# Will this change to a Trainium2 kernel pass its check?

The kernel runs 3 model parts in a row (gptneo, yuan, nllbd) on the 8 cores of one Trainium2 chip. It is written with Tile and Bass and kept as a source tree under src/, which a build step joins into one file. The check builds it, runs it in the instruction-level simulator with the race detector on, and compares the outputs with a reference. The source before the change passes.

## The change

~~~diff
--- a/src/common/bias.py
+++ b/src/common/bias.py
@@ -1,4 +1,5 @@
 def make(k):
+    k.pool.wait_ge(k.sem["qkv_pe"], 3)
     k.pool.tensor_copy(
         k.at["pick"][:, :, :], k.at["ident"][0:8, 0:8].unsqueeze(2).broadcast_to([8, 8, 128])
     ).then_inc(k.sem["pick"], 1)
--- a/src/gptneo/finish.py
+++ b/src/gptneo/finish.py
@@ -10,28 +10,27 @@
     for r in range(8):
         mm = k.pe.matmul(acc, at["perm"][:, :], at["parts"][:, r, :], start=False, stop=r == 7)
     mm.then_inc(sem["sum_pe"], 1)
-    k.act.wait_ge(sem["sum_pe"], 1)
-    k.act.activation(at["y0"][:, :], acc, ACT.Copy).then_inc(sem["sum_act"], 1)
-    k.act.wait_ge(sem["sum_act"], 1)
+    k.dve.wait_ge(sem["sum_pe"], 1)
+    k.dve.tensor_copy(at["y0"][:, :], acc).then_inc(sem["sum_dve"], 1)
+    k.act.wait_ge(sem["sum_dve"], 1)
     k.act.activation(
         at["y0sq"][:, :], at["y0"][:, :], ACT.Square, accum_out=at["msg0"][:, 128:129]
     ).then_inc(sem["sum_act"], 1)
-    k.pe.wait_ge(sem["sum_act"], 1)
+    k.pe.wait_ge(sem["sum_dve"], 1)
     for i in range(2):
         k.pe.transpose(
             k.bank16(5)[:, i * 128 : i * 128 + 128], at["y0"][:, i::2], at["ident"][:, :]
         ).then_inc(sem["sum_pe"], 1)
     k.dve.wait_ge(sem["small"], 16 * SMALL)
     k.dve.tensor_copy(at["g_next32"][:, :], at["g_next"][:, :]).then_inc(sem["sum_dve"], 1)
-    k.dve.wait_ge(sem["sum_dve"], 1)
+    k.dve.wait_ge(sem["sum_dve"], 2)
     k.dve.wait_ge(sem["sum_pe"], 3)
     for i in range(2):
         k.dve.tensor_scalar(
             at["msg0"][:, i * 64 : i * 64 + 64].bitcast(BF16), k.bank16(5)[:, i * 128 : i * 128 + 128],
             at["g_next32"][:, i : i + 1], None, op0=OP.mult,
         ).then_inc(sem["sum_dve"], 1)
-    k.pool.wait_ge(sem["sum_act"], 2)
-    k.pool.wait_ge(sem["sum_dve"], 3)
+    k.pool.wait_ge(sem["sum_act"], 1)
+    k.pool.wait_ge(sem["sum_dve"], 4)
     exchange.gather(k, at["msgs0"][:, :, :], at["msg0"][:, :], "got_y0t")
-    exchange.gather(k, at["y0_all"][:, :, :], at["y0"][:, :], "got_y0")
 
--- a/src/nllbd/load.py
+++ b/src/nllbd/load.py
@@ -17,11 +17,12 @@
     return out + [(k.at[n][:, :, :], tiles(k, n), None) for n in ("w_ck", "w_cv")]
 def loads(k):
     out = [(k.at["w_att"][:, i, :, :], tiles(k, n), ("sc_pe", 2)) for i, n in enumerate(("w_q", "w_k", "w_v", "w_cq"))]
+    quiet = ("got_y1", 16)
     for i, n in enumerate(("w_o", "w_co")):
         src = k.ins[f"nllbd_{n}"][:, :].rearrange("(t p) n -> p t n", p=128)
-        out += [(k.at["w_out"][:, i, t, :], src[:, t, :], None) for t in range(8)]
+        out += [(k.at["w_out"][:, i, t, :], src[:, t, :], quiet) for t in range(8)]
     up = tiles(k, "w_up")
-    out += [(k.at["w_up3"][:, t : t + 2, :], up[:, t : t + 2, :], None) for t in (0, 2, 4, 6)]
+    out += [(k.at["w_up3"][:, t : t + 2, :], up[:, t : t + 2, :], ("got_mix3", 16)) for t in (0, 2, 4, 6)]
     down = k.ins["nllbd_w_down"][:, :].rearrange("(t p) n -> p t n", p=128)
     return out + [(k.at["w_down3"][:, t, :], down[:, t, :], None) for t in range(4)]
 
--- a/src/nllbd/memory.py
+++ b/src/nllbd/memory.py
@@ -8,14 +8,15 @@
         k.pe.wait_ge(sem[f"ring{i % RING}"], LOAD * (i // RING + 1))
     k.pe.wait_ge(sem["small3"], 16 * SMALL)
     k.pe.wait_ge(sem["pick"], 1)
-    k.pe.wait_ge(sem["kt_act"], 16)
-    k.pe.wait_ge(sem["kt_dve"], 16)
+    k.pe.wait_ge(sem["soft_act0"], 2)
+    k.pe.wait_ge(sem["soft_act1"], 2)
+    k.pe.wait_ge(sem["soft_dve0"], 8)
     for a in range(3):
         if a == 2:
             k.pe.wait_ge(sem["mem_act"], 1)
-        pe.transposes(k, 6 + a % 2, [at["mem"][:, a, t::8] for t in range(8)]).then_inc(sem["mem_pe"], 1)
+        pe.transposes(k, a % 2, [at["mem"][:, a, t::8] for t in range(8)]).then_inc(sem["mem_pe"], 1)
         out = at["memt"][:, :, a * 128 : a * 128 + 128]
-        tile = k.bank16(6 + a % 2).rearrange("p (t n) -> p t n", t=8)
+        tile = k.bank16(a % 2).rearrange("p (t n) -> p t n", t=8)
         if a % 2:
             k.dve.wait_ge(sem["mem_pe"], a + 1)
             k.dve.tensor_copy(out, tile).then_inc(sem["mem_dve"], 1)
@@ -25,7 +26,7 @@
     k.pe.wait_ge(sem["mem_act"], 2)
     k.pe.wait_ge(sem["mem_dve"], 1)
     everything = slice(0, 128)
-    keys = k.bank[5][:, 0:384]
+    keys = k.bank[4][:, 0:384]
     pe.chain(k, keys, [(at["w_ck"][:, t, :], at["memt"][:, t, :]) for t in range(8)], stop=False, skip_group_check=True)
     for a in range(3):
         row = bias.along_partitions(k, at["own3"], 4, everything)
@@ -34,12 +35,12 @@
     for a in range(3):
         pairs = [(at["memt"][:, t, a * 128 : a * 128 + 128], at["w_cv"][:, t, :]) for t in range(8)]
         pairs.append(bias.along_columns(k, at["own3"], 5, everything))
-        mm = pe.chain(k, k.bank[7][:, a * 128 : a * 128 + 128], pairs)
+        mm = pe.chain(k, k.bank[5][:, a * 128 : a * 128 + 128], pairs)
     mm.then_inc(sem["mem_pe"], 1)
     k.act.wait_ge(sem["mem_pe"], 4)
     k.act.activation(at["kct"][:, :], keys, ACT.Copy).then_inc(sem["mem_act"], 1)
     k.dve.wait_ge(sem["mem_pe"], 5)
-    k.dve.tensor_copy(at["vc"][:, :], k.bank[7][:, 0:384]).then_inc(sem["mem_dve"], 1)
+    k.dve.tensor_copy(at["vc"][:, :], k.bank[5][:, 0:384]).then_inc(sem["mem_dve"], 1)
     k.dve.wait_ge(sem["small3"], 16 * SMALL)
     k.dve.tensor_copy(at["gb3f"][:, :, :], at["gb3"][:, :, :]).then_inc(sem["mem_dve"], 1)
 
--- a/src/schedule.py
+++ b/src/schedule.py
@@ -17,30 +17,32 @@
 def gptneo_layer(k):
     stream.batch(k, "rows", load.rows(k), k.act)
     stream.batch(k, "small", load.small(k), k.act)
-    stream.batch(k, "cos", yuan_load.small(k), k.act)
-    stream.batch(k, "small3", nllbd_load.small(k), k.act)
     loads = load.loads(k) + yuan_load.projections(k) + yuan_load.keys(k) + nllbd_load.memory(k)
     stream.feed(k, 0, loads + yuan_load.values(k) + nllbd_load.loads(k))
     consts.make(k)
     norm.emit(k)
+    stream.batch(k, "cos", yuan_load.small(k), k.pool)
+    stream.batch(k, "small3", nllbd_load.small(k), k.pool)
     consts.later(k)
     up.emit(k)
     down.emit(k)
-    keys.emit(k, 0, 8)
     finish.emit(k)
 def yuan_layer(k):
-    keys.emit(k, 8, 16)
     project.emit(k)
     rotate.emit(k)
-    keys.emit(k, 16, 32)
-    k.pool.wait_ge(k.sem["qkv_pe"], 3)
     bias.make(k)
     consts.causal(k, nllbd.NEG)
-    scores.emit(k, 0)
-    scores.emit(k, 1)
+    stream.batch(k, "w_o", yuan_load.w_o(k), k.pool)
+    exchange.gather(k, k.at["y0_all"][:, :, :], k.at["y0"][:, :], "got_y0")
+    for n in range(34):
+        if n < 32:
+            keys.emit(k, n)
+        if n >= 2:
+            scores.emit(k, n - 2)
+        if n == 20:
+            soft.emit(k, 0)
+    soft.emit(k, 1)
     memory.emit(k)
-    soft.emit(k, 0)
-    soft.emit(k, 1)
     for h in range(2):
         values.emit(k, h)
     output.emit(k)
--- a/src/yuan/keys.py
+++ b/src/yuan/keys.py
@@ -1,19 +1,18 @@
 from src.common import pe
 from src.common.names import ACT, LOAD, RING
-from src.yuan import config, load
-def emit(k, first, last):
-    at, sem = k.at, k.sem
-    for n in range(first, last):
-        i = config.KEY_LOADS + n
-        k.pe.wait_ge(sem[f"ring{i % RING}"], LOAD * (i // RING + 1))
-        k.pe.wait_ge(sem["kt_dve" if n % 2 else "kt_act"], n // 2)
-        tiles = [at["kv"][:, n, r * 128 : r * 128 + 128] for r in range(8)]
-        pe.transposes(k, 6 + n % 2, tiles).then_inc(sem["kt_pe"], 1)
-        if n % 2:
-            k.dve.wait_ge(sem["kt_pe"], n + 1)
-            k.dve.tensor_copy(at["kt"][:, n, :], k.bank16(7)).then_inc(sem["kt_dve"], 1)
-        else:
-            k.act.wait_ge(sem["kt_pe"], n + 1)
-            k.act.activation(at["kt"][:, n, :], k.bank16(6), ACT.Copy).then_inc(sem["kt_act"], 1)
-            load.w_o(k, n // 2)
+from src.yuan import config
+def emit(k, n):
+    at, sem, i = k.at, k.sem, config.KEY_LOADS + n
+    k.pe.wait_ge(sem[f"ring{i % RING}"], LOAD * (i // RING + 1))
+    k.pe.wait_ge(sem["kt_dve" if n % 2 else "kt_act"], n // 2)
+    tiles = [at["kv"][:, n, r * 128 : r * 128 + 128] for r in range(8)]
+    pe.transposes(k, 6 + n % 2, tiles).then_inc(sem["kt_pe"], 1)
+    out = at["kt"][:, n, :].rearrange("p (f r c) -> p f r c", f=8, r=8)
+    tile = k.bank16(6 + n % 2).rearrange("p (r c f) -> p f r c", f=8, r=8)
+    if n % 2:
+        k.dve.wait_ge(sem["kt_pe"], n + 1)
+        k.dve.tensor_copy(out, tile).then_inc(sem["kt_dve"], 1)
+    else:
+        k.act.wait_ge(sem["kt_pe"], n + 1)
+        k.act.activation(out, tile, ACT.Copy).then_inc(sem["kt_act"], 1)
 
--- a/src/yuan/load.py
+++ b/src/yuan/load.py
@@ -19,6 +19,7 @@
         (k.at["cos"][:, 64:128], k.ins["yuan_cos"][0:1, :].partition_broadcast(128)),
         (k.at["sin"][:, :], k.ins["yuan_sin"][0:1, :].partition_broadcast(128)),
     ]
-def w_o(k, t):
-    k.act.dma_start(k.at["w_o"][:, t, :], k.ins["yuan_w_o"][t * 128 : t * 128 + 128, :]).then_inc(k.sem["w_o"], 16)
+def w_o(k):
+    src = k.ins["yuan_w_o"][:, :].rearrange("(t p) n -> p t n", p=128)
+    return [(k.at["w_o"][:, t : t + 4, :], src[:, t : t + 4, :]) for t in (0, 4, 8, 12)]
 
--- a/src/yuan/output.py
+++ b/src/yuan/output.py
@@ -4,7 +4,7 @@
     at, sem = k.at, k.sem
     k.pool.wait_ge(sem["mix_act"], 2)
     exchange.gather(k, at["mixes"][:, :, :], at["mixt"][:, :], "got_mix")
-    k.pe.wait_ge(sem["w_o"], 16 * 16)
+    k.pe.wait_ge(sem["w_o"], 16 * 4)
     k.pe.wait_ge(sem["qkv_act"], 1)
     acc = k.bank[4][:, 0:256]
     k.pe.matmul(acc, at["unperm"][:, :], at["y0"][:, :], start=True, stop=False)
--- a/src/yuan/scores.py
+++ b/src/yuan/scores.py
@@ -1,16 +1,17 @@
 from src.yuan import rotate
-def emit(k, h):
-    at, sem = k.at, k.sem
-    k.pe.wait_ge(sem["rot_dve"], rotate.SPREAD)
-    k.pe.wait_ge(sem["kt_act"], 8 * h + 8)
-    k.pe.wait_ge(sem["kt_dve"], 8 * h + 8)
-    for m in range(32):
-        block = at["kt"][:, 16 * h + m // 2, :].rearrange("p (r c) -> p r c", r=8)
+def emit(k, n):
+    at, sem, h, g = k.at, k.sem, n // 16, n % 16
+    if n == 0:
+        k.pe.wait_ge(sem["rot_dve"], rotate.SPREAD)
+    k.pe.wait_ge(sem["kt_dve" if n % 2 else "kt_act"], n // 2 + 1)
+    for m in (2 * g, 2 * g + 1):
         for j in range(4):
+            f = 2 * j + m % 2
             mm = k.pe.matmul(
-                k.bank[h][32 * j : 32 * j + 32, 0:128].rearrange("p (r c) -> p r c", r=8),
-                at["spread"][:, 4 * h + j, m * 32 : m * 32 + 32], block[:, :, 2 * j + m % 2 :: 8],
+                k.bank[h][32 * j : 32 * j + 32, 0:128],
+                at["spread"][:, 4 * h + j, m * 32 : m * 32 + 32], at["kt"][:, n, f * 128 : f * 128 + 128],
                 start=m == 0, stop=m == 31, tile_position=(0, 32 * j),
             )
-    mm.then_inc(sem["sc_pe"], 1)
+    if g == 15:
+        mm.then_inc(sem["sc_pe"], 1)
 
~~~

## Review

The diff moves the PSUM banks of src/nllbd/memory.py from 6 and 7 to 0 and 1 for transposes, from 5 to 4 for keys and from 7 to 5 for values. Which lines of src/ address a PSUM bank, and which of them name banks 0, 1, 4 and 5 by a literal number?

~~~text
$ grep -rnE 'bank(16)?[\[(]' src
src/gptneo/down.py:13:                k.bank[n][:, :], at["hidt"][:, j, :], at["w_down"][:, j, n * 512 : n * 512 + 512],
src/gptneo/down.py:22:            k.act.activation(out, k.bank[n][:, :], ACT.Copy).then_inc(sem["down_act"], 1)
src/gptneo/down.py:25:            k.dve.tensor_copy(out, k.bank[n][:, :]).then_inc(sem["down_dve"], 1)
src/gptneo/norm.py:13:    k.pe.transpose(k.bank16(4)[:, 0:32], at["gb_rows"][:, :], at["ident"][0:32, 0:32]).then_inc(sem["n1_pe"], 1)
src/gptneo/norm.py:15:    k.dve.tensor_copy(at["gb"][:, :], k.bank16(4)[:, 0:32]).then_inc(sem["n1_dve"], 1)
src/gptneo/norm.py:20:            k.bank16(t // 4)[:, t % 4 * 128 : t % 4 * 128 + 128], at["h"][:, t * 128 : t * 128 + 128], at["ident"][:, :]
src/gptneo/norm.py:30:            out, tile = at["ht"][:, t, :], k.bank16(q)[:, t % 4 * 128 : t % 4 * 128 + 128]
src/gptneo/up.py:15:                k.bank[4 + j // 4][:, j % 4 * 128 : j % 4 * 128 + 128],
src/gptneo/up.py:22:            k.bank[4 + j // 4][:, j % 4 * 128 : j % 4 * 128 + 128],
src/gptneo/up.py:31:            at["hidt"][:, 4 * half : 4 * half + 4, :], k.bank[4 + half][:, :].rearrange("p (j n) -> p j n", j=4),
src/gptneo/finish.py:6:    acc = k.bank[4][:, 0:256]
src/gptneo/finish.py:22:            k.bank16(5)[:, i * 128 : i * 128 + 128], at["y0"][:, i::2], at["ident"][:, :]
src/gptneo/finish.py:30:            at["msg0"][:, i * 64 : i * 64 + 64].bitcast(BF16), k.bank16(5)[:, i * 128 : i * 128 + 128],
src/nllbd/norm.py:19:        out, tile = at["ht3"][:, t, :], k.bank16(6 + t // 4)[:, t % 4 * 128 : t % 4 * 128 + 128]
src/nllbd/mlp.py:12:                k.bank[0][:, j * 128 : j * 128 + 128], at["w_up3"][:, t, j * 128 : j * 128 + 128], at["ht3"][:, t, :],
src/nllbd/mlp.py:17:            k, k.bank[0][:, j * 128 : j * 128 + 128], [bias.along_partitions(k, at["up3"], j, slice(0, 128))],
src/nllbd/mlp.py:22:    k.act.activation(at["hidt3"][:, :], k.bank[0][:, :], ACT.Relu).then_inc(sem["mlp_act"], 1)
src/nllbd/mlp.py:28:        pe.chain(k, k.bank[2 + n][:, :], pairs).then_inc(sem["mlp_pe"], 1)
src/nllbd/mlp.py:31:    k.act.activation(part[:, 0:512], k.bank[2][:, :], ACT.Copy).then_inc(sem["mlp_act"], 1)
src/nllbd/mlp.py:33:    k.dve.tensor_copy(part[:, 512:1024], k.bank[3][:, :]).then_inc(sem["mlp_dve"], 1)
src/nllbd/project.py:7:    out = k.bank[0][:, place * 128 : place * 128 + 128]
src/nllbd/project.py:20:    pe.chain(k, k.bank[1][:, 0:128], pairs).then_inc(sem["proj_pe"], 1)
src/nllbd/project.py:22:    k.act.activation(at["qkt"][:, :], k.bank[0][:, 0:256], ACT.Copy).then_inc(sem["proj_act"], 1)
src/nllbd/project.py:24:    k.dve.tensor_copy(at["v3"][:, :], k.bank[1][:, 0:128]).then_inc(sem["proj_dve"], 1)
src/nllbd/project.py:28:    k.act.activation(k.at["qct"][:, :], k.bank[0][:, 0:128], ACT.Copy).then_inc(k.sem["proj_act"], 1)
src/nllbd/merge.py:10:        pe.chain(k, k.bank[4 + n][:, :], pairs, stop=False)
src/nllbd/merge.py:17:            mm = pe.chain(k, k.bank[4 + n][:, :], [pair], start=False, stop=t == 7)
src/nllbd/merge.py:24:            k.act.activation(out[:, cols], k.bank[4][:, :], ACT.Copy).then_inc(sem["merge"], 1)
src/nllbd/merge.py:27:            k.dve.tensor_copy(out[:, cols], k.bank[5][:, :]).then_inc(sem["merge"], 1)
src/nllbd/merge.py:30:            k.dve.tensor_tensor(out[:, cols], k.bank[4 + n][:, :], x[:, cols], OP.add).then_inc(sem["merge"], 1)
src/nllbd/memory.py:18:        tile = k.bank16(6 + a % 2).rearrange("p (t n) -> p t n", t=8)
src/nllbd/memory.py:28:    keys = k.bank[5][:, 0:384]
src/nllbd/memory.py:37:        mm = pe.chain(k, k.bank[7][:, a * 128 : a * 128 + 128], pairs)
src/nllbd/memory.py:42:    k.dve.tensor_copy(at["vc"][:, :], k.bank[7][:, 0:384]).then_inc(sem["mem_dve"], 1)
src/nllbd/finish.py:11:    acc = k.bank[1][:, 0:128]
src/nllbd/attend.py:10:        mm = pe.chain(k, k.bank[2 + h][:, 0:keys], [(qt[rows, :], kt[rows, :])], stop=u == 1, tile_position=(64 * h, 0))
src/nllbd/attend.py:12:            mm = pe.chain(k, k.bank[2 + h][:, 0:keys], [(at["ident"][:, :], at["causal"][:, :])], start=False)
src/nllbd/attend.py:17:        scores = k.bank[2 + h][:, 0:keys]
src/nllbd/attend.py:32:        k.act.activation(at["pt3"][:, h, 0:keys], k.bank16(4 + h)[:, 0:keys], ACT.Copy).then_inc(a, 1)
src/nllbd/attend.py:36:        pe.chain(k, k.bank[1][64 * h : 64 * h + 64, 0:128], pairs, tile_position=(0, 64 * h)).then_inc(sem["at_pe"], 1)
(63 lines in all)
~~~

The list printed 40 of 63 lines: outside src/yuan, banks 4 and 5 also serve src/nllbd/merge.py and bank 1 serves src/nllbd/project.py. The src/yuan lines are not among them. The new waits in memory.py name soft_act0, soft_act1 and soft_dve0; which instructions of src/yuan/soft.py raise these, and which banks do they read or fill at the counts 2, 2 and 8?

~~~text
$ cat -n src/yuan/soft.py | sed -n '1,60p'
1	from src.common import softmax
2	from src.common.names import ACT, OP
3	from src.yuan import config, rotate
4	def emit(k, h):
5	    at, sem, d, a = k.at, k.sem, k.sem[f"soft_dve{h}"], k.sem[f"soft_act{h}"]
6	    new, shift, tot = at["s_new"][:, h : h + 1], at["shift"][:, h : h + 1], at["tot"][:, h : h + 1]
7	    p8, scale = at[f"p{h}"], config.SCALE
8	    scores = k.bank[h][:, 0:128]
9	    k.dve.wait_ge(sem["sc_pe"], h + 1)
10	    k.dve.wait_ge(sem["rot_dve"], rotate.SCORE)
11	    k.dve.reduce_max(shift, scores, axis=k.x_axis).then_inc(d, 1)
12	    k.dve.wait_ge(d, 1)
13	    k.dve.tensor_scalar(shift, shift, new, -scale, op0=OP.max, op1=OP.mult).then_inc(d, 1)
14	    k.act.wait_ge(d, 2)
15	    softmax.exp(k, p8[:, :, :], scores.unsqueeze(2).broadcast_to([128, 128, 8]), shift, scale, at["sum"][:, h : h + 1], a)
16	    k.act.activation(at["p_new"][:, h : h + 1], new, ACT.Exp, bias=shift, scale=scale).then_inc(a, 1)
17	    k.dve.wait_ge(a, 2)
18	    k.dve.tensor_scalar(
19	        tot, at["sum"][:, h : h + 1], 0.125, at["p_new"][:, h : h + 1], op0=OP.mult, op1=OP.add
20	    ).then_inc(d, 1)
21	    k.dve.wait_ge(d, 3)
22	    k.dve.reciprocal(tot, tot).then_inc(d, 1)
23	    k.dve.wait_ge(d, 4)
24	    k.dve.tensor_scalar(at[f"inv{h}"][:, :], at["ident"][:, :], tot, None, op0=OP.mult).then_inc(d, 1)
25	    k.dve.tensor_scalar(
26	        at[f"diag{h}"][:, :], at["unperm"][:, :], at["p_new"][:, h : h + 1], tot,
27	        op0=OP.mult, op1=OP.mult,
28	    ).then_inc(d, 1)
29	    k.pe.wait_ge(d, 5)
30	    for r in range(8):
31	        mm = k.pe.matmul(
32	            k.bank[4 + 2 * h + r // 4][:, r % 4 * 128 : r % 4 * 128 + 128],
33	            p8[:, r * 16 : r * 16 + 16, :].rearrange("p a b -> p (a b)"), at[f"inv{h}"][:, :],
34	        )
35	        if r % 4 == 3:
36	            mm.then_inc(sem["pt_pe"], 1)
37	    k.dve.wait_ge(sem["mask"], 2)
38	    for half in range(2):
39	        k.dve.wait_ge(sem["pt_pe"], 2 * h + half + 1)
40	        k.dve.tensor_tensor(
41	            at[f"pd{h}"][:, 4 * half : 4 * half + 4, :], k.bank[4 + 2 * h + half][:, :].rearrange("p (r c) -> p r c", r=4),
42	            at["mask"][:, :].unsqueeze(1).broadcast_to([128, 4, 128]), OP.mult,
43	        ).then_inc(d, 1)
~~~

Soft part h fills banks 4+2h and 5+2h at line 32; soft_act0 and soft_act1 at 2 follow the exponentials of banks 0 and 1 if line 15 adds one, and soft_dve0 at 8 follows the second product at line 41. The diff shows output.py starting bank 4 with wait w_o and qkv_act; which waits stand between that matmul and memory.py's copy of keys?

~~~text
$ cat -n src/yuan/output.py | sed -n '1,50p'
1	from src.common import exchange
2	from src.common.names import ACT
3	def emit(k):
4	    at, sem = k.at, k.sem
5	    k.pool.wait_ge(sem["mix_act"], 2)
6	    exchange.gather(k, at["mixes"][:, :, :], at["mixt"][:, :], "got_mix")
7	    k.pe.wait_ge(sem["w_o"], 16 * 16)
8	    k.pe.wait_ge(sem["qkv_act"], 1)
9	    acc = k.bank[4][:, 0:256]
10	    k.pe.matmul(acc, at["unperm"][:, :], at["y0"][:, :], start=True, stop=False)
11	    k.pe.wait_ge(sem["got_mix"], exchange.ALL)
12	    for t in range(16):
13	        mm = k.pe.matmul(
14	            acc, at["mixes"][:, t // 2, t % 2 * 128 : t % 2 * 128 + 128], at["w_o"][:, t, :], start=False, stop=t == 15
15	        )
16	    mm.then_inc(sem["o_pe"], 1)
17	    k.act.wait_ge(sem["o_pe"], 1)
18	    k.act.activation(at["y1"][:, :], acc, ACT.Copy).then_inc(sem["o_act"], 1)
19	    k.pool.wait_ge(sem["o_act"], 1)
20	    exchange.gather(k, at["y1_all"][:, :, :], at["y1"][:, :], "got_y1")
~~~

In output.py the matmul at line 10 opens bank 4 after waits at lines 7 and 8 only; the got_mix wait at line 11 stands behind it. schedule.py in the diff puts values.emit between memory.emit and output.emit. Which waits does values.emit place on the PE, and which banks does it use, so that the ACT copy of bank 4 may be ordered?

~~~text
$ cat -n src/yuan/values.py | sed -n '1,50p'
1	from src.common.names import ACT, LOAD, RING
2	from src.yuan import config
3	def emit(k, h):
4	    at, sem = k.at, k.sem
5	    bank = k.bank[2 + h]
6	    k.pe.wait_ge(sem["qkv_act"], 1)
7	    k.pe.wait_ge(sem[f"soft_dve{h}"], 6)
8	    k.pe.matmul(
9	        bank[:, 0:128], at["v16"][:, h * 128 : h * 128 + 128], at[f"diag{h}"][:, :], start=True, stop=False,
10	        skip_group_check=True,
11	    )
12	    k.pe.wait_ge(sem[f"soft_dve{h}"], 8)
13	    for g in range(16):
14	        i = config.VALUE_LOADS + 16 * h + g
15	        k.pe.wait_ge(sem[f"ring{i % RING}"], LOAD * (i // RING + 1))
16	        for r in range(8):
17	            weights = at[f"pd{h}"][:, r, :].rearrange("p (j g i) -> p j g i", j=4, i=2)
18	            mm = k.pe.matmul(
19	                bank[:, 8 * g : 8 * g + 8].rearrange("p (j i) -> p j i", i=2),
20	                at["kv"][:, 16 * h + g, r * 128 : r * 128 + 128], weights[:, :, g, :],
21	                start=False, stop=g == 15 and r == 7, skip_group_check=True,
22	            )
23	    mm.then_inc(sem["pv_pe"], 1)
24	    k.act.wait_ge(sem["pv_pe"], h + 1)
25	    k.act.activation(at["mixt"][:, h * 128 : h * 128 + 128], bank[:, 0:128], ACT.Copy).then_inc(sem["mix_act"], 1)
~~~

In values.py the PE waits are qkv_act, soft_dve0 or soft_dve1 and ring semaphores; the part written is bank 2+h. None names mem_act, so bank 4 between memory.py's ACT copy and output.py line 10 hangs on the ring loads of values. Does src/yuan/load.py, which the diff touches and schedule.py feeds, gate values or keys loads on a semaphore that follows that copy?

~~~text
$ cat -n src/yuan/load.py | sed -n '1,40p'
1	def block(past, n):
2	    head = past[:, n // 16, :, :].rearrange("(g f) (p r) e -> g p f (r e)", f=8, r=8)
3	    return head[n % 16, :, :, :]
4	def projections(k):
5	    out = []
6	    for c, n in enumerate("qkv"):
7	        src = k.ins[f"yuan_w_{n}"][:, :].rearrange("(r p i) n -> p r (i n)", p=128, i=2)
8	        out += [(k.at["w_qkv"][:, c, r : r + 2, :], src[:, r : r + 2, :], None) for r in (0, 2, 4, 6)]
9	    return out
10	def keys(k):
11	    past = k.ins["yuan_k_past"][:, :, :, :]
12	    return [(k.at["kv"][:, n, :], block(past, n), ("up_pe", 2) if n < 16 else ("down_pe", 4)) for n in range(32)]
13	def values(k):
14	    past = k.ins["yuan_v_past"][:, :, :, :]
15	    return [(k.at["kv"][:, n, :], block(past, n), ("kt_pe", n + 1)) for n in range(32)]
16	def small(k):
17	    return [
18	        (k.at["cos"][:, 0:64], k.ins["yuan_cos"][0:1, :].partition_broadcast(128)),
19	        (k.at["cos"][:, 64:128], k.ins["yuan_cos"][0:1, :].partition_broadcast(128)),
20	        (k.at["sin"][:, :], k.ins["yuan_sin"][0:1, :].partition_broadcast(128)),
21	    ]
22	def w_o(k, t):
23	    k.act.dma_start(k.at["w_o"][:, t, :], k.ins["yuan_w_o"][t * 128 : t * 128 + 128, :]).then_inc(k.sem["w_o"], 16)
~~~

The values loads at lines 13-15 are gated by kt_pe only, keys by up_pe or down_pe, so these gates bring no order after the ACT copy of bank 4; that hazard stays open on the feed. How does src/common/stream.py, likely the home of the stream calls in schedule.py, issue feed and batch: on which engine, with which ring waits and which increment per load, so that w_o at 16*4 is also decided?

~~~text
$ cat -n src/common/stream.py | sed -n '1,50p'
1	from src.common.names import LOAD, RING
2	AHEAD = 6
3	def feed(k, first, loads):
4	    for i, (dst, src, gate) in enumerate(loads, first):
5	        if gate:
6	            k.sp.wait_ge(k.sem[gate[0]], gate[1])
7	        if i >= AHEAD:
8	            k.sp.wait_ge(k.sem[f"ring{(i - AHEAD) % RING}"], LOAD * ((i - AHEAD) // RING + 1))
9	        k.sp.dma_start(dst, src).then_inc(k.sem[f"ring{i % RING}"], LOAD)
10	def batch(k, sem, loads, engine):
11	    for dst, src in loads:
12	        engine.dma_start(dst, src).then_inc(k.sem[sem], 16)
~~~

stream.py shows feed on SP with a gate, a wait on the load six before and LOAD per load, and batch adding 16 per load, so w_o's four loads reach 64. Nothing there that precedes output.py line 10 follows the ACT copy of bank 4. Where across src/ are mem_act, qkv_act, w_o, got_y1, got_mix3, got_y0 and y0_all raised, waited for or placed?

~~~text
$ grep -rnE 'mem_act|qkv_act|"w_o"|got_y1|got_mix3|got_y0\b|"y0_all"' src
src/gptneo/finish.py:36:    exchange.gather(k, at["y0_all"][:, :, :], at["y0"][:, :], "got_y0")
src/nllbd/memory.py:15:            k.pe.wait_ge(sem["mem_act"], 1)
src/nllbd/memory.py:24:            k.act.activation(out, tile, ACT.Copy).then_inc(sem["mem_act"], 1)
src/nllbd/memory.py:25:    k.pe.wait_ge(sem["mem_act"], 2)
src/nllbd/memory.py:40:    k.act.activation(at["kct"][:, :], keys, ACT.Copy).then_inc(sem["mem_act"], 1)
src/nllbd/load.py:20:    for i, n in enumerate(("w_o", "w_co")):
src/schedule.py:50:    k.dve.wait_ge(sem["got_y1"], exchange.ALL)
src/schedule.py:51:    k.pe.wait_ge(sem["got_y1"], exchange.ALL)
src/schedule.py:57:    attend.emit(k, 0, at["qkt"][:, 0:128], at["qkt"][:, 128:256], [at["v3"]], at["mixt3"][:, :], at["mixes3"][:, :, :], "got_mix3")
src/schedule.py:58:    merge.emit(k, 0, at["mixes3"], "got_mix3", x, at["x2"])
src/schedule.py:76:        k.sp.wait_ge(k.sem["got_y0"], exchange.ALL)
src/schedule.py:77:        k.sp.wait_ge(k.sem["got_y1"], exchange.ALL)
src/schedule.py:79:        for name in ("y0_all", "y1_all", "y2_all"):
src/common/arena.py:50:        ("msg0", [128, 129], F32), ("msgs0", [128, 8, 129], F32), ("y0_all", [128, 8, 256], BF16),
src/common/arena.py:51:        ("w_o", [128, 16, 256], BF16), ("cos", [128, 128], BF16), ("sin", [128, 64], BF16),
src/common/names.py:10:    "got_parts", "got_y0t", "got_y0",
src/common/names.py:11:    "kt_pe", "kt_act", "kt_dve", "rms", "qkv_pe", "qkv_act", "rot_dve", "qt_pe", "spread",
src/common/names.py:12:    "sc_pe", "pt_pe", "soft_dve0", "soft_act0", "soft_dve1", "soft_act1", "pv_pe", "mix_act", "w_o", "o_pe", "o_act",
src/common/names.py:13:    "got_mix", "got_y1",
src/common/names.py:14:    "small3", "pick", "causal", "mem_pe", "mem_act", "mem_dve", "ln", "ln_pe", "ln_act", "ln_dve", "proj_pe", "proj_act", "proj_dve",
src/common/names.py:16:    "got_mix3", "got_mixc", "got_parts3", "got_y2",
src/yuan/output.py:7:    k.pe.wait_ge(sem["w_o"], 16 * 16)
src/yuan/output.py:8:    k.pe.wait_ge(sem["qkv_act"], 1)
src/yuan/output.py:14:            acc, at["mixes"][:, t // 2, t % 2 * 128 : t % 2 * 128 + 128], at["w_o"][:, t, :], start=False, stop=t == 15
src/yuan/output.py:20:    exchange.gather(k, at["y1_all"][:, :, :], at["y1"][:, :], "got_y1")
src/yuan/values.py:6:    k.pe.wait_ge(sem["qkv_act"], 1)
src/yuan/project.py:27:    k.act.activation(at["v16"][:, :], k.bank[5][:, 0:256], ACT.Copy, scale=at["rs"][:, :]).then_inc(sem["qkv_act"], 1)
src/yuan/load.py:23:    k.act.dma_start(k.at["w_o"][:, t, :], k.ins["yuan_w_o"][t * 128 : t * 128 + 128, :]).then_inc(k.sem["w_o"], 16)
~~~

The list shows mem_act waited for at memory.py lines 15 and 25 alone, at 1 and 2, while the keys copy at line 40 raises it third: no instruction waits directly for that copy. Open too is the new gate got_y1 at 16, where schedule.py waits exchange.ALL. Does src/common/exchange.py, imported by output.py, make 16 the full wait for got_y1 or a partial one?

~~~text
$ cat -n src/common/exchange.py | sed -n '1,50p'
1	ALL = 16
2	SENT = 16
3	def gather(k, out, src, sem):
4	    k.pool.remote_dma_broadcast_einops(out, src, k.sem[sem], k.sem["sent"], repeat="R p c -> S p R c")
5	def scatter(k, out, src, sem):
6	    k.pool.remote_dma_broadcast_einops(out, src, k.sem[sem], k.sem["sent"], rearrange="R p S c -> S p R c")
~~~

ALL is 16 at line 1, so the new gates at 16 equal the full wait of schedule.py line 51; that count is no partial wait. Open are bank 4 and the bytes of y0_all, w_o and cos, whose writes move in time. The grep pointed to src/common/arena.py lines 50-51: with which tiles do y0_all, w_o and cos share bytes?

~~~text
$ cat -n src/common/arena.py | sed -n '1,80p'
1	from math import prod
2	from src.common.names import BF16, F32
3	BASE, END = 16512, 229344
4	A = BASE
5	B = A + 65536
6	D = B + 65536
7	E = D + 24576
8	LANES = (
9	    (A, 65536, (("w_up", [128, 16, 1024], BF16), ("w_down", [128, 8, 2048], BF16))),
10	    (B + 40960, 24576, (
11	        ("x", [128, 2048], BF16), ("h", [128, 2048], BF16), ("ht", [128, 16, 128], BF16),
12	        ("hidt", [128, 8, 128], BF16), ("part", [128, 8, 256], BF16), ("parts", [128, 8, 256], BF16),
13	        ("b_up", [1, 1024], BF16),
14	    )),
15	    (A, 65536, (("kv", [128, 32, 1024], BF16),)),
16	    (B, 65536, (("kt", [128, 32, 1024], BF16),)),
17	    (D, 24576, (("w_qkv", [128, 3, 8, 512], BF16),)),
18	    (D, 24576, (
19	        ("mem", [128, 3, 1024], BF16), ("memt", [128, 8, 384], BF16), ("w_ck", [128, 8, 128], BF16),
20	        ("w_cv", [128, 8, 128], BF16), ("kct", [128, 384], BF16), ("vc", [128, 384], BF16), ("gb3f", [128, 6, 8], F32),
21	        ("pick", [8, 8, 128], BF16), ("causal", [128, 128], BF16),
22	    )),
23	    (B, 65536, (
24	        ("w_att", [128, 4, 8, 128], BF16), ("w_out", [128, 2, 8, 1024], BF16), ("w_up3", [128, 8, 512], BF16),
25	        ("w_down3", [128, 4, 1024], BF16),
26	    )),
27	    (A, 65536, (
28	        ("h3", [128, 1024], BF16), ("ht3", [128, 8, 128], BF16), ("stats3", [128, 2, 6], F32), ("mv3", [128, 2], F32),
29	        ("rstd3", [128, 1], F32), ("qkt", [128, 256], BF16), ("qct", [128, 128], BF16), ("v3", [128, 128], BF16),
30	        ("p3", [128, 2, 384], F32), ("pn3", [128, 2, 384], BF16), ("pt3", [128, 2, 384], BF16), ("shift3", [128, 2], F32),
31	        ("tot3", [128, 2], F32), ("mixt3", [128, 128], BF16), ("mixtc", [128, 128], BF16), ("x2", [128, 1024], F32),
32	        ("x3", [128, 1024], F32), ("hidt3", [128, 512], BF16), ("part3", [128, 8, 128], BF16), ("x3_own", [128, 128], F32),
33	        ("y2", [128, 128], BF16),
34	    )),
35	    (E, 8192, (*((f"turn{i}", [128, 256], F32) for i in (1, 2, 3, 4)),)),
36	    (E, 8192, (
37	        ("p0", [128, 128, 8], BF16), ("p1", [128, 128, 8], BF16), ("pd0", [128, 8, 128], BF16), ("pd1", [128, 8, 128], BF16),
38	    )),
39	    (E, 8192, (("y1_all", [128, 8, 256], BF16),)),
40	    (E + 8192, 16384, (("spread", [128, 8, 1024], BF16),)),
41	    (E + 8192, 16384, (
42	        ("mixes3", [128, 8, 128], BF16), ("mixesc", [128, 8, 128], BF16), ("parts3", [128, 8, 128], BF16),
43	        ("y2_all", [128, 8, 128], BF16),
44	    )),
45	    (E + 24576, END - E - 24576, (
46	        ("ident", [128, 128], BF16), ("perm", [128, 128], BF16), ("unperm", [128, 128], BF16), ("ones", [1, 128], BF16), ("mhalf", [128, 1], F32),
47	        ("gb_rows", [32, 128], BF16), ("gb", [128, 32], F32), ("b_down", [1, 256], BF16),
48	        ("g_next", [128, 2], BF16), ("g_next32", [128, 2], F32), ("stats", [128, 4, 6], F32), ("mv", [128, 2], F32),
49	        ("rstd", [128, 1], F32), ("x_own", [128, 256], BF16), ("y0", [128, 256], BF16), ("y0sq", [128, 256], BF16),
50	        ("msg0", [128, 129], F32), ("msgs0", [128, 8, 129], F32), ("y0_all", [128, 8, 256], BF16),
51	        ("w_o", [128, 16, 256], BF16), ("cos", [128, 128], BF16), ("sin", [128, 64], BF16),
52	        ("ms", [128, 1], F32), ("rs", [128, 1], F32), ("q16", [128, 256], BF16), ("v16", [128, 256], BF16),
53	        ("s_new", [128, 2], F32), ("p_new", [128, 2], F32), ("shift", [128, 2], F32), ("sum", [128, 2], F32), ("tot", [128, 2], F32),
54	        ("of8", [128, 8], F32), ("mask", [128, 128], F32), ("inv0", [128, 128], BF16), ("inv1", [128, 128], BF16),
55	        ("diag0", [128, 128], BF16), ("diag1", [128, 128], BF16),
56	        ("mixt", [128, 256], BF16), ("mixes", [128, 8, 256], BF16), ("y1", [128, 256], BF16),
57	        ("gb3", [128, 6, 8], BF16), ("own3", [7, 128], BF16), ("wide3", [2, 1024], BF16), ("up3", [4, 128], BF16),
58	    )),
59	)
60	def spots():
61	    out = {}
62	    for base, room, tensors in LANES:
63	        at = base
64	        for name, shape, dtype in tensors:
65	            out[name] = (at, shape, dtype)
66	            at += -(-prod(shape[1:]) * (4 if dtype == F32 else 2) // 32) * 32
67	        assert at <= base + room, (tensors[0][0], at - base, room)
68	    return out
69	def place(nc, name, offset, shape, dtype):
70	    return nc.alloc_sbuf_tensor_at(name, shape, dtype, offset=offset)
~~~

arena.py lines 45-57 lay y0_all, w_o and cos one after another with the other tiles of one lane, each at bytes of its own, so their later writes meet no other tile there. Banks of src/yuan were missing from the first list, and the interleaved keys and scores use 6, 7, 0 and 1, memory 0, 1, 4 and 5. Which banks does src/yuan/rotate.py take, and with which engine?

~~~text
$ grep -rnE 'bank|accs?\b|wait_ge|then_inc' src/yuan/rotate.py
3:def products(k, bank, t1, t2):
5:    x = bank[:, 0:256].rearrange("p (h t e) -> p h t e", h=2, t=2)
9:    k.dve.scalar_tensor_tensor(t1, bank[:, 0:256].rearrange("p (h e) -> p h e", h=2), rs, cos, OP.mult, OP.mult).then_inc(d, 1)
10:    k.dve.scalar_tensor_tensor(t2[:, :, 0, :], x[:, :, 1, :], rs, sin, OP.mult, OP.mult).then_inc(d, 1)
11:    k.dve.scalar_tensor_tensor(t2[:, :, 1, :], x[:, :, 0, :], rs, sin, OP.mult, OP.mult).then_inc(d, 1)
14:    k.dve.tensor_tensor(out[:, :, 0, :], t1[:, :, 0, :], t2[:, :, 0, :], OP.subtract).then_inc(d, 1)
15:    k.dve.tensor_tensor(out[:, :, 1, :], t1[:, :, 1, :], t2[:, :, 1, :], OP.add).then_inc(d, 1)
19:    k.dve.wait_ge(sem["cos"], 48)
20:    k.dve.wait_ge(sem["rms"], 3)
21:    k.dve.wait_ge(sem["qkv_pe"], 1)
22:    products(k, k.bank[3], at["turn1"][:, :].rearrange("p (h e) -> p h e", h=2), split("turn2"))
23:    k.dve.wait_ge(d, 3)
25:    k.pe.wait_ge(d, 5)
28:            k.bank16(2)[:, h * 128 : h * 128 + 128], at["q16"][:, h * 128 : h * 128 + 128], at["ident"][:, :]
29:        ).then_inc(sem["qt_pe"], 1)
30:    k.dve.wait_ge(sem["qkv_pe"], 2)
31:    products(k, k.bank[4], at["turn3"][:, :].rearrange("p (h e) -> p h e", h=2), split("turn4"))
32:    k.dve.wait_ge(sem["qt_pe"], 2)
33:    k.dve.wait_ge(sem["spread"], 1)
34:    k.dve.tensor_copy(at["spread"][:, :, 0::33], k.bank16(2)[:, 0:256].rearrange("p (w m) -> p w m", m=32)).then_inc(d, 1)
35:    k.dve.wait_ge(d, 8)
37:    k.dve.wait_ge(d, 11)
38:    k.dve.tensor_tensor(at["turn2"][:, :], at["q16"][:, :], at["turn1"][:, :], OP.mult).then_inc(d, 1)
39:    k.dve.wait_ge(d, 12)
42:    ).then_inc(d, 1)
~~~

The read of src/common/arena.py closed the SBUF side for y0_all, w_o and cos. The bank 4 question turns on what the detector takes as order between engines. Where in docs/ is the race detector described, and does it judge PSUM accesses by order?

~~~text
$ grep -rnE '[Rr]ace detect|detector|happens.before|vector clock' docs
(library or docs, not printed)
~~~

rotate.py takes banks 2, 3 and 4; the bank lines of project.py were not all printed. The docs grep pointed to docs/trainium-docs/memories/02-psum.md line 206: by that line the simulator's race detector raises PsumBankConflict when two engines access the same bank × quadrant and nothing orders them, whatever the bytes; the full rule was not read. Does src/nllbd/memory.py, whose PE waits at lines 15 and 25 the earlier grep printed, hold any PE wait after the keys copy at line 40?

~~~text
$ cat -n src/nllbd/memory.py | sed -n '1,60p'
1	from src.common import bias, pe
2	from src.common.names import ACT, LOAD, RING
3	from src.nllbd import config
4	from src.nllbd.load import SMALL
5	def emit(k):
6	    at, sem = k.at, k.sem
7	    for i in range(config.MEM_LOADS, config.MEM_LOADS + 5):
8	        k.pe.wait_ge(sem[f"ring{i % RING}"], LOAD * (i // RING + 1))
9	    k.pe.wait_ge(sem["small3"], 16 * SMALL)
10	    k.pe.wait_ge(sem["pick"], 1)
11	    k.pe.wait_ge(sem["kt_act"], 16)
12	    k.pe.wait_ge(sem["kt_dve"], 16)
13	    for a in range(3):
14	        if a == 2:
15	            k.pe.wait_ge(sem["mem_act"], 1)
16	        pe.transposes(k, 6 + a % 2, [at["mem"][:, a, t::8] for t in range(8)]).then_inc(sem["mem_pe"], 1)
17	        out = at["memt"][:, :, a * 128 : a * 128 + 128]
18	        tile = k.bank16(6 + a % 2).rearrange("p (t n) -> p t n", t=8)
19	        if a % 2:
20	            k.dve.wait_ge(sem["mem_pe"], a + 1)
21	            k.dve.tensor_copy(out, tile).then_inc(sem["mem_dve"], 1)
22	        else:
23	            k.act.wait_ge(sem["mem_pe"], a + 1)
24	            k.act.activation(out, tile, ACT.Copy).then_inc(sem["mem_act"], 1)
25	    k.pe.wait_ge(sem["mem_act"], 2)
26	    k.pe.wait_ge(sem["mem_dve"], 1)
27	    everything = slice(0, 128)
28	    keys = k.bank[5][:, 0:384]
29	    pe.chain(k, keys, [(at["w_ck"][:, t, :], at["memt"][:, t, :]) for t in range(8)], stop=False, skip_group_check=True)
30	    for a in range(3):
31	        row = bias.along_partitions(k, at["own3"], 4, everything)
32	        mm = pe.chain(k, keys[:, a * 128 : a * 128 + 128], [row], start=False, stop=a == 2, skip_group_check=True)
33	    mm.then_inc(sem["mem_pe"], 1)
34	    for a in range(3):
35	        pairs = [(at["memt"][:, t, a * 128 : a * 128 + 128], at["w_cv"][:, t, :]) for t in range(8)]
36	        pairs.append(bias.along_columns(k, at["own3"], 5, everything))
37	        mm = pe.chain(k, k.bank[7][:, a * 128 : a * 128 + 128], pairs)
38	    mm.then_inc(sem["mem_pe"], 1)
39	    k.act.wait_ge(sem["mem_pe"], 4)
40	    k.act.activation(at["kct"][:, :], keys, ACT.Copy).then_inc(sem["mem_act"], 1)
41	    k.dve.wait_ge(sem["mem_pe"], 5)
42	    k.dve.tensor_copy(at["vc"][:, :], k.bank[7][:, 0:384]).then_inc(sem["mem_dve"], 1)
43	    k.dve.wait_ge(sem["small3"], 16 * SMALL)
44	    k.dve.tensor_copy(at["gb3f"][:, :, :], at["gb3"][:, :, :]).then_inc(sem["mem_dve"], 1)
~~~

memory.py ends at line 44 and has no PE wait after line 26, so none after the keys copy at line 40. With the edit, bank 4 is read by ACT there and opened again by the PE at output.py line 10. Does the check report those two accesses as an unordered pair?

## Verdict

1. The change moves memory after soft(1), its keys from bank 5 to 4 and its values from bank 7 to 5. ACT copies keys at memory.py line 40, raising mem_act for the third time.
2. Before: soft ran after memory, so ACT's exponentials followed the copy, and the soft_dve waits in values.py lines 7 and 12 carried that order to the PE. Keys also lay in bank 5, not output's bank 4.
3. Now: output.py line 10 starts bank 4 on the PE after w_o and qkv_act only. got_mix, at line 11, comes behind it.
4. values.py waits for qkv_act, soft_dve and ring counts. The soft steps now precede memory; the values loads are gated by kt_pe. mem_act is awaited in src/ at memory.py lines 15 and 25 alone, at 1 and 2. Nothing read orders the copy before line 10. This weighs most and should fire: ACT read against PE write.
5. Closed: exchange.py line 1 makes ALL 16, so the got_y1 and got_mix3 gates are full waits; stream.py line 12 adds 16 for each of four w_o loads; arena.py lines 45-57 give y0_all, w_o and cos bytes of their own; kt's new layout matches the scores' slices.
6. Open, weighed lower: project.py's banks against the early key transposes, the increment inside softmax.exp, and the Pool order around the moved batches, not fully read.

Forecast: data race.

## The check

~~~text
tile_stack_gptneo_yuan_nllbd.py: 36 modules, 1001 lines
E   concourse.bass_interp.WorkerRaceCondition: Worker process crashed during simulation: 1 (exit code 1), 2 (exit code 1), 3 (exit code 1), 4 (exit code 1), 5 (exit code 1), 6 (exit code 1), 7 (exit code 1), 8 (exit code 1)
E   Worker 1 raised bass_rust.PsumBankConflict: PSUM bank conflict (core 0): PE WRITE(bank4) and the earlier Activation READ(bank4) both use PSUM bank 4, partitions 0-31, and nothing orders them: the earlier instruction is Activation instruction #43 and engine PE is only synchronized with Activation instructions through #42. Two engines may not access one 2048-byte PSUM bank within the same 32-partition quadrant at the same time, reads included and whether or not their bytes overlap (here partitions 0-127 on Activation and 0-127 on PE): the bank is one single-ported RAM per partition and the hardware does not arbitrate. On trn2 the NEFF runs to completion and NRT reports TRAINIUM_NC_ERROR_TYPE_PSUM_COLLISION (NRT_EXEC_COMPLETED_WITH_ERR, code 1004), a colliding read can return corrupted data and a colliding Activation or DVE write is mostly dropped; measured for every pairing of a PE write, an Activation read or write and a DVE read or write in one block, clean across quadrants and across banks. Order the two with a semaphore wait, or put them on different banks. (neuron-cc's schedul
E   Prior Instruction I-1866 : ACT Activation wait:S[mem_pe]>=4 out=[dt.bfloat16@timed_kernel/kct_110_set:[[384, 128], [1, 384]]] in=[dt.float32@bank4_set:[[512, 128], [1, 384]], 0, 1, 0] func=ActivationFunctionType.Copy  update:S[mem_act]++1 layer=timed_kernel
E   Current Instruction I-2175 :  PE Matmult wait:S[qkv_act]>=1 out=[dt.float32@bank4_set:[[512, 128], [1, 256]]] in=[dt.bfloat16@timed_kernel/y0_168_set:[[256, 128], [1, 256]], dt.bfloat16@timed_kernel/unperm_156_set:[[128, 128], [1, 128]]] start_tensor_calc=True stop_tensor_calc=False tile_size=(128, 128) tile_position=(0, 0)  layer=timed_kernel
E   Prior READ AP: PhysicalAccessPattern(ap=[[512, 128], [1, 384]], offset=0, dtype=dt.float32, dynamic_ap_info=None, memref='bank4', memsetref='bank4_set', shape_register=None, bass_ap=None)
E   Current WRITE AP: PhysicalAccessPattern(ap=[[512, 128], [1, 256]], offset=0, dtype=dt.float32, dynamic_ap_info=None, memref='bank4', memsetref='bank4_set', shape_register=None, bass_ap=None)
E   Prior Instruction Traceback:
E     File "test_sim_stack_gptneo_yuan_nllbd.py", line 1161, in test_tile_stack_gptneo_yuan_nllbd
E       _rtest()
E     File "test_sim_stack_gptneo_yuan_nllbd.py", line 867, in test_tile_stack_gptneo_yuan_nllbd
E       _ret = tile_stack_gptneo_yuan_nllbd_kernel(tc, ins, outs)
E     File "src/main.py:13, in tile_stack_gptneo_yuan_nllbd_kernel
E       schedule__run(k)
E     File "src/schedule.py:75, in schedule__run
E       schedule__yuan_layer(k)
E     File "src/schedule.py:45, in schedule__yuan_layer
E       nllbd_memory__emit(k)
E     File "src/nllbd/memory.py:41, in nllbd_memory__emit
E       k.act.activation(at["kct"][:, :], keys, common_names__ACT.Copy).then_inc(sem["mem_act"], 1)
E   Current Instruction Traceback:
E     File "test_sim_stack_gptneo_yuan_nllbd.py", line 1161, in test_tile_stack_gptneo_yuan_nllbd
E       _rtest()
E     File "test_sim_stack_gptneo_yuan_nllbd.py", line 867, in test_tile_stack_gptneo_yuan_nllbd
E       _ret = tile_stack_gptneo_yuan_nllbd_kernel(tc, ins, outs)
E     File "src/main.py:13, in tile_stack_gptneo_yuan_nllbd_kernel
E       schedule__run(k)
E     File "src/schedule.py:75, in schedule__run
E       schedule__yuan_layer(k)
E     File "src/schedule.py:48, in schedule__yuan_layer
E       yuan_output__emit(k)
E     File "src/yuan/output.py:10, in yuan_output__emit
E       k.pe.matmul(acc, at["unperm"][:, :], at["y0"][:, :], start=True, stop=False)
E   (The other workers' errors are in this exception's `raised`, and on stderr.)
1 failed
~~~

## Finding the cause

The check answered yes: worker 1 reports PsumBankConflict on bank 4 between the ACT copy of keys and the PE matmul at src/yuan/output.py line 10, with PE synchronized only through Activation instruction 42. The printed memory.py raises mem_act three times per run: twice at the ACT copies of transposed tiles (line 24, a = 0 and 2), once at the keys copy. Does a PE wait for the third cure the conflict?

The message names bank 4: Activation instruction 43, the copy of keys to kct at line 41 of the changed src/nllbd/memory.py, reads it, and the PE matmul at src/yuan/output.py line 10 writes it unordered. The change put keys in k.bank[4] and moved memory.emit behind both soft.emit calls in src/schedule.py. The ACT copy waits for mem_pe at 4 and raises mem_act to 3, but the PE waits for mem_act at 1 and 2 only. In values.py the PE then waits for soft steps issued before memory, and line 10 of output.py waits for w_o and qkv_act. Before the change, soft's exponentials followed the copy on ACT and passed that order on; keys were in bank 5.

~~~diff
--- a/src/yuan/output.py
+++ b/src/yuan/output.py
@@ -6,6 +6,7 @@
     exchange.gather(k, at["mixes"][:, :, :], at["mixt"][:, :], "got_mix")
     k.pe.wait_ge(sem["w_o"], 16 * 4)
     k.pe.wait_ge(sem["qkv_act"], 1)
+    k.pe.wait_ge(sem["mem_act"], 3)
     acc = k.bank[4][:, 0:256]
     k.pe.matmul(acc, at["unperm"][:, :], at["y0"][:, :], start=True, stop=False)
     k.pe.wait_ge(sem["got_mix"], exchange.ALL)
~~~

The PE will wait until the keys copy has raised mem_act to 3 before it opens bank 4, so the conflict should go. The copy stands on ACT ahead of the values copies and needs only mem_pe at 4, so no deadlock should follow, and the check likely passes.

~~~text
tile_stack_gptneo_yuan_nllbd.py: 36 modules, 1002 lines
Relative error of output 0 in the simulator: 2.730e-03
Relative error of output 1 in the simulator: 4.034e-03
Relative error of output 2 in the simulator: 6.542e-03
1 passed
~~~

## Why

The change puts the keys tile of src/nllbd/memory.py in bank 4 and moves memory.emit behind both soft.emit calls in src/schedule.py. ACT copies that bank to kct and raises mem_act to 3, but no PE wait covered that copy before src/yuan/output.py line 10 opened bank 4; the soft_dve waits in src/yuan/values.py count steps issued before memory. The first run reported PsumBankConflict between these two accesses. With a PE wait for mem_act at 3 in output.py the next run passed. The runs do not separate the bank move from the reordering. In these versions, the output matmul's opening of bank 4 held where an earlier PE wait covered the bank's last reader, soft_dve0 at 8 before the change and mem_act at 3 after the repair, and failed where none did.

Read before the verdict: src/yuan/soft.py:1-60, src/yuan/output.py:1-50, src/yuan/values.py:1-50, src/yuan/load.py:1-40, src/common/stream.py:1-50, src/common/exchange.py:1-50, src/common/arena.py:1-80, src/nllbd/memory.py:1-60.
